# Will this change to a Trainium2 kernel pass its check?

The kernel runs 3 model parts in a row (gemma, jetmoe, whisper) on the 8 cores of one Trainium2 chip. It is written with Tile and Bass and kept as a source tree under src/, which a build step joins into one file. The check builds it, runs it in the instruction-level simulator with the race detector on, and compares the outputs with a reference. The source before the change passes.

## The change

~~~diff
--- a/src/common/plan.py
+++ b/src/common/plan.py
@@ -28,7 +28,6 @@
     },
 )
 _ALL = {"const": (_end(_GEMMA, "gates"), 1568)}
-_GEMMA["own"] = (_GEMMA["h2"][0] + 6144, 2304)
 _GEMMA["w1_down"] = (_GEMMA["w1"][0], 8064)
 _GEMMA["rows"] = (_GEMMA["w2"][0], 18432)
 _GEMMA["mine"] = (_end(_GEMMA, "rows"), 4736)
@@ -86,12 +85,11 @@
         "v": 3,
         "q": (4, 5),
         "rot": 7,
-        "scores": (6, 0),
+        "scores": 6,
         "pT": 1,
         "mix": 7,
         "g_a2": 0,
-        "g_m2": 4,
-        "g_m": 5,
+        "g_m2": 2,
         "y": (2, 3),
         "row_y": 1,
         "row_x": 7,
--- a/src/common/stream.py
+++ b/src/common/stream.py
@@ -16,9 +16,7 @@
 def as_row(ap):
     return ap.rearrange("(o n) -> o n", o=1)
 def in_steps(tile, src, step):
-    n = tile.shape[1]
-    cuts = [slice(i, min(i + step, n)) for i in range(0, n, step)]
-    return Load([tile], [(tile[:, cut], src[:, cut]) for cut in cuts])
+    return Load([tile], [(tile[:, i : i + step], src[:, i : i + step]) for i in range(0, tile.shape[1], step)])
 def whole(tile, src):
     return Load([tile], [(tile[:], src)])
 class Stream:
--- a/src/gemma/attention.py
+++ b/src/gemma/attention.py
@@ -14,7 +14,7 @@
     first = max(t - 2, 0)
     keys = list(range(first, t + 1))
     n = P * len(keys)
-    s = k.map.bank("scores", [P, n], turn=t)
+    s = k.map.bank("scores", [P, n])
     for u in sorted({j // 2 for j in keys}):
         mine = [j for j in keys if j // 2 == u]
         lo, count = mine[0], len(mine)
@@ -29,7 +29,6 @@
     nc.vector.tensor_tensor_reduce(
         out=th, in0=th, in1=mask, scale=-CAP, scalar=BIG, op0=ALU.add, op1=ALU.min, accum_out=st[:, 0:1]
     )
-    yield
     exponentials(nc, p, th, st[:, 0:1], -1.0, st[:, 1:2])
     divide_rows(nc, p, st[:, 1:2], st[:, 2:3])
     yield
--- a/src/gemma/config.py
+++ b/src/gemma/config.py
@@ -1,4 +1,4 @@
-from src.common.types import EIGHT, N_CORES, P
+from src.common.types import EIGHT, N_CORES
 T = 512
 NT = 4
 D = 2304
@@ -14,11 +14,6 @@
 SCORE = 0.0625 / CAP
 NEG = -1.0e30
 BIG = 3.0e38
-TURNED = [(slice(144 * j, 144 * j + P), slice(144 * j + P, 144 * j + 144)) for j in range(2)]
-def by_feature(ap, j):
-    return ap.rearrange("p (i s j) -> p i s j", s=9, j=2)[:, :, :, j]
-def by_turned(ap, j):
-    return ap[:, 144 * j : 144 * j + 144].rearrange("p (s i) -> p i s", s=9)
 def input_shard_spec():
     return {
         "w_q": (None, EIGHT),
--- a/src/gemma/down.py
+++ b/src/gemma/down.py
@@ -3,7 +3,7 @@
 from src.common.matmul import accumulate, scaled_sum
 from src.common.norms import square_sum
 from src.common.types import ALU, P, SP
-from src.gemma.config import COLS, D, NG, ROOT_D, by_feature, by_turned
+from src.gemma.config import COLS, D, NG, ROOT_D
 from src.gemma.oproj import scale
 ORDER = [(r, g, j) for some in (range(6), (6, 7)) for g in range(NG) for r in some for j in range(3)]
 def down(k, t):
@@ -17,10 +17,9 @@
     square_sum(nc, y[:], k.mine[t][:, 2:3], k.junk[:], ROOT_D)
     nc.vector.tensor_tensor(out=k.y2[t % 2][:], in0=y[:], in1=k.g_m2[:], op=ALU.mult)
 def output_columns(k, t):
-    own, r = k.own[t], scale(k, t, "z")
-    for j in range(2):
-        scaled_sum(k.nc, by_feature(own[:], j), by_feature(k.y2[t % 2][:], j), r, by_turned(k.x1[:, t, :], j))
-    k.ex_out.everyone(k.out_all[t][:], own[:], **slots(1)).wait()
+    own = k.x1[:, t, :]
+    scaled_sum(k.nc, own, k.y2[t % 2][:], scale(k, t, "z"), own)
+    k.ex_out.everyone(k.out_all[t][:], own, **slots(1)).wait()
 def store(k, tiles):
     moves = []
     for t in tiles:
--- a/src/gemma/loads.py
+++ b/src/gemma/loads.py
@@ -1,13 +1,18 @@
+import concourse.bass as bass
 from src.common.stream import Load, as_row, by_partition, by_tile, in_steps, whole
-from src.common.types import P
-from src.gemma.config import COLS, D, KD
-def load_gains(k):
-    ins = k.ins
-    small = [(k.ga_raw[:], by_partition(ins["g_a"])), (k.gm_raw[:], as_row(ins["g_m"]))]
-    small += [(k.g2_raw[:, i], as_row(ins[name])) for i, name in enumerate(("g_a2", "g_m2"))]
-    k.stream.aside(k.nc.scalar, small)
-def rest(k, name):
-    return whole(k.w_rest[name], by_partition(k.ins[name])[:, 16:KD])
+from src.common.types import N_CORES, P
+from src.gemma.config import COLS, D
+def load_gain(k):
+    k.stream.aside(k.nc.scalar, [(k.ga_raw[:], by_partition(k.ins["g_a"]))])
+def load_columns(k):
+    mine = bass.ds(k.index.on(k.nc.scalar) * COLS, COLS)
+    k.stream.aside(k.nc.scalar, [(k.xs[:], by_tile(k.ins["x"])[:, :, mine])])
+def rest(k, which):
+    w, pieces = k.w_rest[which], []
+    for r in range(N_CORES):
+        rows = k.ins[which][COLS * r + 256 : COLS * (r + 1), :].rearrange("(i j) c -> i j c", j=2)
+        pieces += [(w[16 * r : 16 * r + 16, j, :], rows[:, j, :]) for j in range(2)]
+    return Load([w], pieces)
 def load_attention(k):
     ins = k.ins
     def by_row(tile, name, step):
@@ -16,20 +21,29 @@
         rows = ins["x"][P * t : P * t + P, :]
         return Load([k.x[t]], [(k.x[t][:, c : c + 768], rows[:, c : c + 768]) for c in range(0, D, 768)])
     tables = [(k.rot_raw[:, i], by_tile(ins[name])) for i, name in enumerate(("cos", "sin"))]
-    wk, wv, wq = by_row(k.wk, "w_k", 6), by_row(k.wv, "w_v", 6), by_row(k.wq, "w_q", 3)
+    small = [(k.g2_raw[:, i], as_row(ins[name])) for i, name in enumerate(("g_a2", "g_m2"))]
+    small.append((k.gm_raw[:], by_partition(ins["g_m"][0:256])))
+    small.append((k.gr_raw[:], ins["g_m"][256:288].rearrange("(i j) -> i j", j=2)))
+    wk, wv, wq = by_row(k.wk, "w_k", 6), by_row(k.wv, "w_v", 6), by_row(k.wq, "w_q", 6)
     wo = in_steps(k.wo, by_tile(ins["w_o"]), 2)
-    loads = [x(0), x(1), wk, Load([k.rot_raw], tables), wv, x(2), x(3), wq, wo]
+    loads = [x(0), x(1), wk, Load([k.rot_raw], tables), wv, x(2), x(3)]
+    loads += [Load([k.g2_raw, k.gm_raw, k.gr_raw], small), wq, wo]
     names = ("w_gate", "w_up")
     loads += [*(main_rows(k, name, 0, 2) for name in names), *(rest(k, name) for name in names)]
     k.stream.section("gemma_first", loads, window=[(8, 8)])
 def main_rows(k, name, g, step):
-    return in_steps(k.w_all[name, g], by_partition(k.ins[name])[:, 0:16, 384 * g : 384 * (g + 1)], step)
+    w = k.w_all[name, g]
+    dst = w[:].rearrange("p (R j) c -> p R j c", j=2)
+    src = k.ins[name].rearrange("(R q) c -> R q c", q=COLS)[:, 0:256, 384 * g : 384 * (g + 1)]
+    src = src.rearrange("R (p j) c -> p R j c", j=2)
+    cuts = [(slice(r, r + step), j) for r in range(0, N_CORES, step) for j in range(2)]
+    return Load([w], [(dst[:, rs, j, :], src[:, rs, j, :]) for rs, j in cuts])
 def load_gate_up(k, g, after):
     k.map.free(f"w{g}")
     for name in ("w_gate", "w_up"):
         k.w_all[name, g] = k.map.tile(f"w{g}", f"{name}{g}", [P, 16, 384])
-    loads = [main_rows(k, name, g, 2) for name in ("w_gate", "w_up")]
-    k.stream.section(f"gemma_gate_up{g}", loads, after=after, window=[(0, 5)])
+    loads = [main_rows(k, name, g, 4) for name in ("w_gate", "w_up")]
+    k.stream.section(f"gemma_gate_up{g}", loads, after=after, window=[(0, 4)])
 def load_down(k, region, count, old=None):
     k.map.free(old or region)
     rows = k.ins["w_down"].rearrange("(n i p) c -> n p i c", p=P, i=2)
--- a/src/gemma/oproj.py
+++ b/src/gemma/oproj.py
@@ -1,11 +1,9 @@
-import concourse.bass as bass
-from src.common.exchange import stacked
+from src.common.exchange import slots, stacked
 from src.common.matmul import accumulate_in_steps, copy, evacuate_scaled, scaled_sum, turn
 from src.common.norms import rsqrt_of_rows, share_as_rows, square_sum
-from src.common.registers import by_core
 from src.common.spread import diagonal, sum_rows
 from src.common.types import ALU, BF16, DVE, N_CORES, P
-from src.gemma.config import COLS, EPS, ROOT_D, TURNED, by_feature, by_turned
+from src.gemma.config import COLS, EPS, ROOT_D
 def landed_rows(t):
     return slice(32 * t, 32 * t + 2 * N_CORES)
 def share(k, t, n):
@@ -23,25 +21,21 @@
 def scale(k, t, n):
     i, ones = 2 * "yxz".index(n), k.const.ones[landed_rows(t), 0:1]
     return rsqrt_of_rows(k, "sum_" + n, k.rows[n][landed_rows(t), :], ones, EPS, k.r[t][:, i : i + 2])
-def column_register(k):
-    k.column = by_core(k, DVE, k.nc.vector, dict(column=lambda rank: COLS * rank))["column"]
 def residual(k, t):
     r = scale(k, t, "y")
-    yield
-    x = k.x[t][:, bass.ds(k.column, COLS)]
-    for j in range(2):
-        scaled_sum(k.nc, by_turned(k.x1[:, t, :], j), by_feature(k.yg[t][:], j), r, by_feature(x, j))
+    scaled_sum(k.nc, k.x1[:, t, :], k.yg[t][:], r, k.xs[:, t, :])
     yield
     square_sum(k.nc, k.x1[:, t, :], k.mine[t][:, 1:2], k.junk[:], ROOT_D)
 def mlp_input(k, t):
     nc, x1 = k.nc, k.x1[:, t, :]
+    main, rest = (x1[:, cols].rearrange("p (m j) -> p j m", j=2) for cols in (slice(0, 256), slice(256, 288)))
     ps = k.map.bank("x1T", [P, 4, P], BF16)
-    turn(nc, k.const.ident, [(ps[:, j, :], x1[:, main]) for j, (main, _) in enumerate(TURNED)])
-    turn(nc, k.const.ident, [(ps[0:16, 2 + j, :], x1[:, rest]) for j, (_, rest) in enumerate(TURNED)])
+    turn(nc, k.const.ident, [(ps[:, j, :], main[:, j, :]) for j in range(2)])
+    turn(nc, k.const.ident, [(ps[0:16, 2 + j, :], rest[:, j, :]) for j in range(2)])
     a, b = k.x1T[t]
     evacuate_scaled(nc, DVE, a[:], ps[:, 0:2, :], k.gm[:])
-    how = dict(repeat="R (s i) j q -> S (R i) (s j) q", sizes=dict(i=16, j=2))
-    k.ex.everyone(k.h_main[t][:], a[:], **how).wait()
+    landing = k.h_main[t][:].rearrange("p (R j) q -> p R j q", j=2)
+    k.ex.everyone(landing, a[:], **slots(2)).wait()
     k.last_x1T = evacuate_scaled(nc, DVE, b[:], ps[0:16, 2:4, :], k.gr[:])
     k.ex.everyone(k.h_rest[t][:], b[:], **stacked(2)).wait()
 def mlp_scale(k, t):
--- a/src/gemma/order_attention.py
+++ b/src/gemma/order_attention.py
@@ -2,25 +2,24 @@
 from src.common.types import ACT, DVE, P
 from src.gemma.attention import attend, make_mask
 from src.gemma.config import KD, NT
-from src.gemma.loads import load_attention, load_gains, load_gate_up
-from src.gemma.oproj import column_register, mlp_input, output_projection, residual, share
+from src.gemma.loads import load_attention, load_columns, load_gain, load_gate_up
+from src.gemma.oproj import mlp_input, output_projection, residual, share
 from src.gemma.plan import open_early, place_attention, place_loads, place_mlp
 from src.gemma.qkv import (
-    input_scale, input_stats, load_tables, make_gain, make_row_gain, make_turned_gain, project_k, project_q, project_v, rotary_tables,
+    input_scale, input_stats, load_tables, make_gain, make_row_gain, project_k, project_q, project_v, rotary_tables,
     rotate_k, transpose_x,
 )
 def begin(k):
     place_loads(k)
     place_attention(k)
     place_mlp(k)
-    load_gains(k)
+    load_gain(k)
     open_early(k)
     load_attention(k)
     k.const.make_ones()
     load_tables(k)
     k.index.on(k.nc.scalar)
     k.warm = Warm(k, make_zeros(k, "w2"))
-    column_register(k)
     k.warm(9, 7)
     k.const.make_identity()
     make_mask(k)
@@ -46,71 +45,61 @@
     transpose_x(k, 3, (2,), ACT)
     input_stats(k, 2)
     input_stats(k, 3)
+    load_columns(k)
     run(project_k(k, 1))
-    run(rotate_k(k, 0))
+    rotate_k(k, 0)
     input_scale(k, 1)
     run(project_v(k, 1))
     run(k.rot1, 1)
 def gains(k):
     k.g_a2 = make_row_gain(k, "work", "g_a2", 0)
     k.g_m2 = make_row_gain(k, "keep", "g_m2", 1)
-    make_turned_gain(k)
+    k.gm = make_gain(k, "work", "gm", k.gm_raw[:], [P, 2])
+    k.gr = make_gain(k, "work", "gr", k.gr_raw[:], [16, 2])
 def attention(k):
     q0, q1, q2, q3 = (project_q(k, t) for t in range(NT))
-    a0, a1, k.a2, k.a3 = (attend(k, t) for t in range(NT))
-    k1 = rotate_k(k, 1)
+    a0, a1, a2, k.a3 = (attend(k, t) for t in range(NT))
     run(q0)
-    run(q1, 1)
     run(k.rot1)
+    gains(k)
     run(q1, 1)
     run(a0, 1)
-    run(q1, 2)
+    run(q1)
     run(a0, 1)
     run(q2, 1)
-    run(a0, 1)
-    run(q1)
-    run(q2, 1)
+    run(a1, 1)
     run(a0)
-    run(q2, 1)
+    rotate_k(k, 1)
+    run(q2)
     run(a1, 1)
-    run(k1, 1)
-    run(q2, 1)
-    run(a1, 1)
-    run(k1)
-    run(q2, 1)
-    run(q3, 3)
-    run(a1, 1)
-    run(q2)
-    run(q3, 1)
+    run(q3, 2)
     run(a1)
+    run(a2, 1)
     run(q3)
-    run(k.a2, 1)
+    run(a2, 1)
     run(k.a3, 1)
-    run(k.a2, 2)
-    run(k.a3, 1)
+    run(a2)
 def output(k):
     o0, o1, o2, k.o3 = (output_projection(k, t) for t in range(NT))
     r0, r1, *k.residuals = (residual(k, t) for t in range(NT))
     run(o0, 1)
-    run(k.a2)
     run(k.a3, 1)
     run(o0, 2)
     run(k.a3)
     share(k, 0, "y")
-    gains(k)
     run(o0)
     run(o1, 3)
     k.warm(3, 5)
     share(k, 1, "y")
     run(o1)
-    k.warm(4, 5)
-    run(r0, 2)
+    run(r0, 1)
     run(o2, 1)
     mlp_input(k, 0)
     run(r0)
     run(o2, 2)
-    run(r1, 2)
+    k.warm(2, 5)
     share(k, 2, "y")
+    run(r1, 1)
     run(o2)
     run(k.o3, 1)
     mlp_input(k, 1)
@@ -118,7 +107,6 @@
     run(r1)
     share(k, 0, "x")
     run(k.o3, 2)
-    k.warm(4, 5)
 def attention_half(k):
     for part in (begin, project, attention, output):
         part(k)
--- a/src/gemma/order_mlp.py
+++ b/src/gemma/order_mlp.py
@@ -7,6 +7,7 @@
 from src.gemma.plan import place_hidden
 def first_units(k):
     k.hid = {}
+    place_hidden(k, range(3))
     s0, s1, s2, s3 = (mlp_scale(k, t) for t in range(NT))
     u0, u1, u2, u3 = (gate_up(k, 0, t, t) for t in range(NT))
     r2, r3 = k.residuals
@@ -14,39 +15,38 @@
     share(k, 3, "y")
     run(k.o3)
     share(k, 1, "x")
-    run(r2, 2)
+    run(r2, 1)
     run(u0, 1)
     mlp_input(k, 2)
     run(r2)
     run(s0, 1)
     run(u0, 1)
-    run(r3, 2)
+    share(k, 2, "x")
+    run(r3)
     run(s0)
     run(u0)
-    run(u1, 1)
+    run(u1, 2)
+    share(k, 3, "x")
     mlp_input(k, 3)
-    run(r3)
-    share(k, 2, "x")
-    run(u1, 1)
     run(s1, 1)
     run(u1, 1)
-    share(k, 3, "x")
     run(s1)
     run(u1)
-    run(u2, 2)
+    run(u2, 3)
     run(s2, 1)
-    run(u2, 1)
-    place_hidden(k, range(NT))
+    place_hidden(k, (3,))
     k.ex.settle()
     k.ex_hid = k.net.open(k.hid.values(), sends=12, lanes=5)
     load_gate_up(k, 2, None)
     load_down(k, "wo", 8)
+    send_hidden(k, 0, 0, 0)
+    send_hidden(k, 0, 1, 1)
     run(u3, 1)
     run(s2)
     run(u2)
+    send_hidden(k, 0, 2, 2)
+    run(u3, 1)
     run(s3, 1)
-    for t in range(3):
-        send_hidden(k, 0, t, t)
     run(u3, 1)
     run(s3)
     run(u3)
@@ -86,5 +86,5 @@
     share(k, NT - 1, "z")
 def end(k):
     k.ex_out.settle()
-    k.map.free("keep", "mine", "own")
+    k.map.free("keep", "mine")
 
--- a/src/gemma/plan.py
+++ b/src/gemma/plan.py
@@ -10,8 +10,10 @@
     k.wk = m.tile("hid2", "wk", [P, KD, P])
     k.wv = m.tile("hid2", "wv", [P, KD, P])
     k.wo = m.tile("wo", "wo", [P, 16, COLS])
+    k.xs = m.tile("work", "xs", [P, NT, COLS])
     k.g2_raw = m.tile("w1", "g2_raw", [1, 2, COLS])
-    k.gm_raw, k.gm_row = (m.tile("w1", name, [1, COLS]) for name in ("gm_raw", "gm_row"))
+    k.gm_raw = m.tile("work", "gm_raw", [P, 2])
+    k.gr_raw = m.tile("work", "gr_raw", [16, 2])
     k.w_all, k.w_rest, k.w_down = {}, {}, []
     for name in ("w_gate", "w_up"):
         k.w_rest[name] = m.tile("wr", f"{name}_rest", [P, 2, FC])
@@ -72,6 +74,5 @@
     k.row["z"], k.rows["z"] = (m.tile("mine", name, [P, P]) for name in ("row_z", "rows_z"))
     k.parts["z"] = [m.tile("mine", f"parts_z{t}", [P, 2]) for t in range(NT)]
     k.out_all = [m.tile("rows", f"out{t}", [P, N_CORES, COLS]) for t in range(NT)]
-    k.own = [m.tile("own", f"own{t}", [P, COLS]) for t in range(NT)]
     k.ex_out = k.net.open([k.rows["z"], *k.out_all], sends=8, lanes=8)
 
--- a/src/gemma/qkv.py
+++ b/src/gemma/qkv.py
@@ -1,9 +1,8 @@
-from src.common.matmul import accumulate, accumulate_in_steps, copy, evacuate_scaled, product, turn
+from src.common.matmul import accumulate, accumulate_in_steps, copy, evacuate_scaled, turn
 from src.common.norms import rsqrt, square_sum
-from src.common.order import run
 from src.common.spread import spread_row
 from src.common.types import ACT, AF, ALU, BF16, DVE, F32, P
-from src.gemma.config import COLS, EPS, KD, ROOT_D, TURNED, by_feature, by_turned
+from src.gemma.config import COLS, EPS, KD, ROOT_D
 def load_tables(k):
     k.nc.scalar.activation(out=k.junk[:, 0:1], in_=k.const.ones32[:, 0:1], func=AF.Exp)
 def make_gain(k, region, name, raw, shape):
@@ -14,14 +13,6 @@
     ps = k.map.bank(name, [P, COLS])
     spread_row(k, ps[:], k.g2_raw[:, i, :])
     return make_gain(k, region, name, ps[:], [P, COLS])
-def make_turned_gain(k):
-    row, ps = k.gm_row, k.map.bank("g_m", [P, 4])
-    for j, (main, rest) in enumerate(TURNED):
-        copy(k.nc, DVE, by_turned(row[:], j), by_feature(k.gm_raw[:], j))
-        product(k.nc, ps[:, j : j + 1], row[:, main], k.const.ident[0:1, 0:1])
-        product(k.nc, ps[0:16, 2 + j : 3 + j], row[:, rest], k.const.ident[0:1, 0:1])
-    k.gm = make_gain(k, "work", "gm", ps[:, 0:2], [P, 2])
-    k.gr = make_gain(k, "work", "gr", ps[0:16, 2:4], [16, 2])
 def input_stats(k, t):
     square_sum(k.nc, k.x[t][:], k.sx[:, t : t + 1], k.junk_x[:], ROOT_D)
 def input_scale(k, u):
@@ -55,11 +46,10 @@
     tokens = slice(P * (t % 2), P * (t % 2) + P)
     for h in range(2):
         pairs = [(k.wq[:, kk, P * h : P * h + P], k.xT[t // 2][:, kk, tokens]) for kk in range(KD)]
-        yield from accumulate_in_steps(k.nc, ps[:, h, :], pairs, (8, 17))
+        yield from accumulate_in_steps(k.nc, ps[:, h, :], pairs, (8, 17) if h == 0 else (8,))
     raw = k.q_raw[t % 2]
     copy(k.nc, ACT, raw[:], ps[:])
-    yield
-    run(rotate(k, k.qT[t][:], raw[:], slice(P * t, P * t + P), k.tmp_q))
+    rotate(k, k.qT[t][:], raw[:], slice(P * t, P * t + P), k.tmp_q)
 def rotary_tables(k, u):
     nc = k.nc
     for i in range(2):
@@ -79,8 +69,7 @@
     nc.vector.tensor_tensor(out=a, in0=raw, in1=k.cs[:, 0:1, cols].to_broadcast(shape), op=ALU.mult)
     for h in range(2):
         nc.vector.tensor_tensor(out=b[:, h, :], in0=raw[:, 1 - h, :], in1=k.cs[:, 1 + h, cols], op=ALU.mult)
-    yield
     nc.vector.tensor_tensor(out=out, in0=a, in1=b, op=ALU.add)
 def rotate_k(k, u):
-    return rotate(k, k.kT[u][:], k.k_raw[u][:], slice(256 * u, 256 * u + 256), k.tmp_k)
+    rotate(k, k.kT[u][:], k.k_raw[u][:], slice(256 * u, 256 * u + 256), k.tmp_k)
 
~~~

## Review

The diff removes the own region from src/common/plan.py, adds the tiles xs, gm_raw and gr_raw to the work region, and changes the banks of scores, g_m2 and g_m. This look asks which offsets and sizes the regions work, keep, mine, rows, w1 and the removed own have.

~~~text
$ cat -n src/common/plan.py | sed -n '1,75p'
1	SBUF_BYTES = 212_832
2	BANK_BYTES = 2048
3	N_BANKS = 8
4	def _stack(base, sizes):
5	    spans = {}
6	    for name, size in sizes.items():
7	        spans[name] = (base, size)
8	        base += size
9	    return spans
10	def _end(spans, name):
11	    return sum(spans[name])
12	_GEMMA = _stack(
13	    0,
14	    {
15	        "hid0": 18432,
16	        "hid1": 18432,
17	        "hid2": 18432,
18	        "hid3": 18432,
19	        "wo": 9216,
20	        "h2": 18432,
21	        "wr": 9216,
22	        "w0": 24576,
23	        "w1": 24576,
24	        "w2": 24576,
25	        "work": 22400,
26	        "keep": 4288,
27	        "gates": 256,
28	    },
29	)
30	_ALL = {"const": (_end(_GEMMA, "gates"), 1568)}
31	_GEMMA["own"] = (_GEMMA["h2"][0] + 6144, 2304)
32	_GEMMA["w1_down"] = (_GEMMA["w1"][0], 8064)
33	_GEMMA["rows"] = (_GEMMA["w2"][0], 18432)
34	_GEMMA["mine"] = (_end(_GEMMA, "rows"), 4736)
35	def _slots(*places):
36	    spans = [(_GEMMA[name][0] + offset + 8192 * i, 8192) for name, offset, count in places for i in range(count)]
37	    return {f"slot{i}": span for i, span in enumerate(spans)}
38	_JETMOE = {
39	    **_slots(("w1", 8064, 2), ("wr", 0, 1), ("hid0", 0, 2), ("hid1", 0, 2), ("hid2", 0, 2), ("hid3", 0, 2)),
40	    "shared": (_GEMMA["work"][0], 16896),
41	    "early": (_GEMMA["work"][0] + 16896, 5504),
42	    "gates": _GEMMA["gates"],
43	    "route": (_GEMMA["h2"][0], 4512),
44	    "hidden": (_GEMMA["h2"][0], 3200),
45	    "zeros": (_GEMMA["wr"][0] + 8192, 1024),
46	    "hs_all": (_GEMMA["hid3"][0] + 16384, 11264),
47	    "arrive": (_GEMMA["h2"][0], 8192),
48	    "near": (_GEMMA["h2"][0] + 8192, 10240),
49	    "xT": (_GEMMA["w0"][0], 16384),
50	    "routed": (_GEMMA["w0"][0], 16384),
51	    "rows": (_GEMMA["w0"][0] + 16384, 16256),
52	    "sg": (_GEMMA["rows"][0], 14784),
53	    "temp": (_GEMMA["mine"][0], 3584),
54	    "keep": _GEMMA["keep"],
55	    "send": (_GEMMA["work"][0], 8192),
56	    "dense_a": (_GEMMA["hid3"][0] + 16384, 11264),
57	    "dense_b": (_GEMMA["rows"][0], 11264),
58	    "dense_w": (_GEMMA["h2"][0], 18432),
59	}
60	def _on(name, offset, size):
61	    return (_JETMOE[name][0] + offset, size)
62	_WHISPER = {
63	    "x": (_end(_JETMOE, "temp"), 2560),
64	    "load1": _on("sg", 0, 18432),
65	    "load2": _on("hs_all", 0, 11264),
66	    "load3": _on("shared", 8192, 8704),
67	    "keep": _on("keep", 0, 4288),
68	    "temp": _on("temp", 0, 3584),
69	    "w_mid": _on("slot5", 0, 18432),
70	    "w_up": _on("slot7", 0, 18432),
71	    "w_down": _on("slot3", 0, 18432),
72	    "memT": _on("slot9", 0, 16384),
73	    "kv": _on("routed", 0, 16384),
74	    "land": _on("slot0", 0, 16384),
75	    "small": _on("slot2", 0, 8192),
~~~

Lines 12-34 give work 22400 bytes and keep 4288 bytes, put own inside h2 at 6144 and rows on w2; they do not show how overlapping regions are kept apart. From the hunk at line 86 of the same file, this look asks which other names share the banks 6, 0, 2, 4 and 5 that scores, g_m2 and g_m move between.

~~~text
$ cat -n src/common/plan.py | sed -n '76,150p'
76	    "residual": _on("early", 0, 5504),
77	    "late1": _on("rows", 0, 12288),
78	    "residual2": _on("rows", 12288, 3968),
79	    "late2": _on("arrive", 0, 8192),
80	}
81	PLAN = {"all": _ALL, "gemma": _GEMMA, "jetmoe": _JETMOE, "whisper": _WHISPER}
82	BANKS = {
83	    "gemma": {
84	        "xT": (0, 1, 6),
85	        "k": 2,
86	        "v": 3,
87	        "q": (4, 5),
88	        "rot": 7,
89	        "scores": (6, 0),
90	        "pT": 1,
91	        "mix": 7,
92	        "g_a2": 0,
93	        "g_m2": 4,
94	        "g_m": 5,
95	        "y": (2, 3),
96	        "row_y": 1,
97	        "row_x": 7,
98	        "row_z": 0,
99	        "sum_y": 0,
100	        "sum_x": 6,
101	        "sum_z": 0,
102	        "x1T": 0,
103	        "r2": 6,
104	        "w_gate": (4, 2),
105	        "w_up": (5, 3),
106	        "w_gate_section": (0, 2, 4),
107	        "w_up_section": (1, 3, 5),
108	        "y2": (6, 7),
109	    },
110	    "jetmoe": {
111	        "route": 5,
112	        "weigh": 4,
113	        "all": tuple(range(N_BANKS)),
114	        "x_turned": (6, 0),
115	        "shared": (0, 0, 6, 0),
116	        "shared_turned": (6, 7),
117	        "shared_rows": (6, 7),
118	        "gathered": (1, 2, 3, 4, 5, 7),
119	        "dense": (1, 2, 3, 6),
120	        "cut": ({"vector": 0, "scalar": 1}, {"vector": 2, "scalar": 3}, {"vector": 4}, {"scalar": 5}),
121	        "turned": ((6, 7), (6, 7), (6, 7), (6, 7)),
122	        "sums": ({"vector": 0, "scalar": 1}, {"vector": 2, "scalar": 3}, {"vector": 2}, {"scalar": 3}),
123	    },
124	    "whisper": {
125	        "hT": (7, 5),
126	        "x_own": 4,
127	        "qk": 6,
128	        "v": 7,
129	        "qkT": 5,
130	        "qkcT": 7,
131	        "self_scores": (6, 5, 7),
132	        "self_pT": 6,
133	        "self_mix": 5,
134	        "memT": (0, 1),
135	        "kv": (2, 3, 4),
136	        "kv_last": (6, 7),
137	        "columns": (5, 6),
138	        "gram": 7,
139	        "cq_rows": 0,
140	        "cq_gb": 5,
141	        "cq": 7,
142	        "cqT": 7,
143	        "cqcT": 5,
144	        "cross_scores": (0, 3),
145	        "cross_pT": (0, 1, 3, 4),
146	        "norm": 0,
147	        "cross_mix": (2, 5),
148	        "up_rows": (0, 1),
149	        "upgb": 4,
150	        "x2T": 7,
~~~

The region table at lines 12-34 of src/common/plan.py still leaves open which tiles lie in each region. From the hunks at lines 10 and 72 of src/gemma/plan.py, this look asks which tiles work, keep, mine, h2, hid2, rows and w1 hold, and when each is placed, so that the new xs, gm_raw and gr_raw can be counted.

~~~text
$ cat -n src/gemma/plan.py | sed -n '1,78p'
1	from src.common.arena import Space
2	from src.common.types import F32, N_CORES, P
3	from src.gemma.config import COLS, D, FC, HD, KD, NG, NT, T
4	def place_loads(k):
5	    m: Space = k.map
6	    k.ga_raw = m.tile("work", "ga_raw", [P, KD])
7	    k.rot_raw = m.tile("w1", "rot_raw", [P, 2, NT, P])
8	    k.x = [m.tile("hid0", f"x{t}", [P, D]) for t in range(NT)]
9	    k.wq = m.tile("hid2", "wq", [P, KD, HD])
10	    k.wk = m.tile("hid2", "wk", [P, KD, P])
11	    k.wv = m.tile("hid2", "wv", [P, KD, P])
12	    k.wo = m.tile("wo", "wo", [P, 16, COLS])
13	    k.g2_raw = m.tile("w1", "g2_raw", [1, 2, COLS])
14	    k.gm_raw, k.gm_row = (m.tile("w1", name, [1, COLS]) for name in ("gm_raw", "gm_row"))
15	    k.w_all, k.w_rest, k.w_down = {}, {}, []
16	    for name in ("w_gate", "w_up"):
17	        k.w_rest[name] = m.tile("wr", f"{name}_rest", [P, 2, FC])
18	        k.w_all[name, 0] = m.tile("w0", f"{name}0", [P, 16, 384])
19	def place_attention(k):
20	    m = k.map
21	    k.xT = [m.tile("hid1", f"xT{u}", [P, KD, 256]) for u in range(2)]
22	    k.mixT = [m.tile("hid3", f"mixT{t}", [P, N_CORES, 2, P]) for t in range(NT)]
23	    k.cs = m.tile("w1", "cs", [P, 3, T])
24	    k.rot = m.tile("w1", "rot", [P, 2, NT, P])
25	    k.k_mine = [m.tile("w2", f"k_mine{u}", [P, 256]) for u in range(2)]
26	    k.v_mine = [m.tile("w2", f"v_mine{u}", [P, 2, P]) for u in range(2)]
27	    k.k_raw = [m.tile("w1", f"k_raw{u}", [P, 2, 256]) for u in range(2)]
28	    k.kT = [m.tile("w1", f"kT{u}", [P, 2, 256]) for u in range(2)]
29	    k.v = [m.tile("w1", f"v{u}", [P, 2, 2, P]) for u in range(2)]
30	    k.tmp_k = [m.tile("w1", f"tmp_k{i}", [P, 2, 256]) for i in range(2)]
31	    k.tmp_q = [m.tile("w1", f"tmp_q{i}", [P, 2, P]) for i in range(2)]
32	    k.q_raw = [m.tile("w1", f"q_raw{i}", [P, 2, P]) for i in range(2)]
33	    k.qT = [m.tile("w2", f"qT{t}", [P, 2, P]) for t in range(NT)]
34	    k.mix = [m.tile("w2", f"mix{t}", [P, 2, P]) for t in range(NT)]
35	    k.att = [
36	        m.tiles("w2", [(f"th{i}", [P, 384], F32), (f"p{i}", [P, 384]), (f"pT{i}", [P, 384])])
37	        | m.tiles("work", [(f"st{i}", [P, 8], F32)])
38	        for i in range(2)
39	    ]
40	    k.yg = [m.tile("w2", f"yg{t}", [P, COLS], F32) for t in range(NT)]
41	    k.junk = m.tile("keep", "junk", [P, COLS])
42	    k.junk_x = m.tile("w2", "junk_x", [P, D])
43	    k.sx, k.sx_eps, k.ra = (m.tile("work", name, [P, NT], F32) for name in ("sx", "sx_eps", "ra"))
44	def place_mlp(k):
45	    m = k.map
46	    k.h_main = [m.tile("h2", f"h_main{t}", [P, 16, P]) for t in range(NT)]
47	    k.h_rest = [m.tile("h2", f"h_rest{t}", [P, 2, P]) for t in range(NT)]
48	    k.row = {n: m.tile("work", f"row_{n}", [P, P]) for n in "yx"}
49	    k.rows = {n: m.tile("work", f"rows_{n}", [P, P]) for n in "yx"}
50	    k.parts = {n: [m.tile("work", f"parts_{n}{t}", [P, 2]) for t in range(NT)] for n in "yx"}
51	    k.mine = [m.tile("keep", f"mine{t}", [P, 8], F32) for t in range(NT)]
52	    k.r = [m.tile("keep", f"roots{t}", [P, 8], F32) for t in range(NT)]
53	    k.x1 = m.tile("keep", "x1_mine", [P, NT, COLS])
54	    k.x1T = [(m.tile("work", f"x1T{t}", [P, 2, P]), m.tile("work", f"x1r{t}", [16, 2, P])) for t in range(NT)]
55	    k.r2 = m.tile("work", "r2", [P, NT, P], F32)
56	    k.diag = m.tile("work", "diag", [P, P], F32)
57	    k.gate = m.tile("work", "gate", [P, 3, P], F32)
58	    k.gelu = [m.tile("work", f"gelu{i}", [P, 3, P]) for i in range(2)]
59	    k.up = [m.tile("work", f"up{i}", [P, 3, P]) for i in range(2)]
60	    k.hid_mine = [m.tile("work", f"hid_mine{i}", [P, 3, P]) for i in range(5)]
61	def open_early(k):
62	    landing = [*k.k_raw, *k.v, *k.mixT, *k.rows.values(), *k.h_main, *k.h_rest]
63	    k.ex = k.net.open(landing, sends=24, lanes=6)
64	def place_hidden(k, tiles):
65	    for t in tiles:
66	        k.map.free(f"hid{t}")
67	        k.hid.update({(t, g): k.map.tile(f"hid{t}", f"hid{t}{g}", [P, N_CORES, 3, P]) for g in range(NG)})
68	def place_output(k):
69	    m = k.map
70	    m.free("h2", "w2", "wr")
71	    k.y2 = [m.tile("mine", f"y2_{i}", [P, COLS], F32) for i in range(2)]
72	    k.row["z"], k.rows["z"] = (m.tile("mine", name, [P, P]) for name in ("row_z", "rows_z"))
73	    k.parts["z"] = [m.tile("mine", f"parts_z{t}", [P, 2]) for t in range(NT)]
74	    k.out_all = [m.tile("rows", f"out{t}", [P, N_CORES, COLS]) for t in range(NT)]
75	    k.own = [m.tile("own", f"own{t}", [P, COLS]) for t in range(NT)]
76	    k.ex_out = k.net.open([k.rows["z"], *k.out_all], sends=8, lanes=8)
~~~

The lines show x in hid0, wq, wk and wv in hid2, x1 in keep, and landing tiles opened for exchanges. Hazards: bank 6 or 2 shared, hid0-hid2 replaced sooner, x1 sent in place, lane counts under a new send order. How does src/common/exchange.py, imported in src/gemma/oproj.py, define slots, stacked, everyone and open, and how are lanes counted?

~~~text
$ cat -n src/common/exchange.py | sed -n '1,80p'
1	import concourse.bass as bass
2	from concourse.kernels.custom_comms import collective
3	from src.common.topology import Topology
4	from src.common.types import ALL, ALU, POOL, as_ap
5	RING = 42
6	EVERY_PAIR = 16
7	def _dims(n):
8	    return " ".join("abcd"[:n])
9	def slots(n):
10	    return dict(repeat=f"R p {_dims(n)} -> S p R {_dims(n)}")
11	def stacked(n):
12	    return dict(repeat=f"R p {_dims(n)} -> S (R p) {_dims(n)}")
13	def dealt(n):
14	    return dict(rearrange=f"R (S p) {_dims(n)} -> S (R p) {_dims(n)}")
15	class Arrival:
16	    def __init__(self, block, slot, count, landing):
17	        self.block, self.slot, self.count, self.landing = block, slot, count, landing
18	    def wait(self):
19	        self.block.cc.wait_inc(self.slot, self.count, acquire=self.landing)
20	class Exchange:
21	    STREAMS = 4
22	    def __init__(self, tc):
23	        self.tc, self.nc = tc, tc.nc
24	        self.topology = Topology(tc)
25	        self.opened = 0
26	    def open(self, outs, sends, lanes, ledger=False):
27	        block = Block(self, f"stream{self.opened % self.STREAMS}", outs, sends, lanes, ledger, first=not self.opened)
28	        self.opened += 1
29	        return block
30	    def sum_to_owners(self, parts, mine):
31	        collective(self.tc, "ReduceScatter", ALU.add, ALL, ins=[parts], outs=[mine])
32	class Block:
33	    def __init__(self, net, stream, outs, sends, lanes, ledger, first):
34	        self.net, self.nc, self.ledger = net, net.nc, ledger
35	        n = RING if first else sends + lanes
36	        self.block = net.tc.collective(
37	            replica_groups=ALL, shared_outs=[as_ap(o) for o in outs], sems=n, stream=stream
38	        )
39	        self.cc = self.block.__enter__()
40	        slots = list(self.cc.sems)[n - sends - lanes :]
41	        self.arrivals, self.lanes = slots[:sends], slots[sends:]
42	        self.unread = []
43	        self.unread_by_root = []
44	    @property
45	    def last_send(self):
46	        return self.cc.last_trigger
47	    def _sent(self):
48	        if self.block is not None:
49	            self.block.__exit__(None, None, None)
50	            self.block = None
51	    def _lane(self):
52	        if self.ledger:
53	            return self.lanes[0]
54	        lane = self.lanes.pop(0)
55	        self.lanes.append(lane)
56	        while any(u[0] is lane for u in self.unread):
57	            self._settle_oldest()
58	        return lane
59	    def everyone(self, dst, src, tracked=False, **pattern):
60	        slot, how = self.arrivals.pop(0), {}
61	        if not tracked:
62	            lane = how["local_sem"] = self._lane()
63	            self.unread.append((lane, self.nc.gpsimd.remote_dma_broadcast_local_sem_inc, [src]))
64	        count = self.cc.remote_dma_broadcast_einops(dst, src, remote_sem=slot, **how, **pattern)
65	        self._sent()
66	        return Arrival(self, slot, count, [dst])
67	    def both(self, piece):
68	        return self.swap(lambda parity: [(flip, [piece(parity)]) for flip in (1, 0)])
69	    def swap(self, moves):
70	        slot, lane, topology = self.arrivals.pop(0), self._lane(), self.net.topology
71	        for arm, rank in topology.arms(POOL):
72	            chosen, transfers = moves(rank % 2), []
73	            for n, (flip, pieces) in enumerate(chosen):
74	                peer = topology.peer(arm, rank ^ flip).pa
75	                to = [([src], [bass.Dst(dst, rid=peer.rid, pnc=peer.pnc, write_sem=slot.sem)]) for dst, src in pieces]
76	                mask = topology.share(arm, rank ^ flip, n, len(chosen))
77	                copy = dict(pieces=to, alu_op=bass.HOSTGEN_ALU_COPY)
78	                transfers.append(bass.RemoteDMATransfer(dma_engine_mask=mask, **copy))
79	            self.cc.remote_dma_fused(transfers, local_sem=lane)
80	        every = [piece for parity in range(2) for _, pieces in moves(parity) for piece in pieces]
~~~

The lines read so far leave open in which order the sends, hidden placements and frees run. From the hunks of src/gemma/order_mlp.py, this look asks what the old first_units does, what stands after run(u3), and where load_gate_up and send_hidden run.

~~~text
$ cat -n src/gemma/order_mlp.py | sed -n '1,80p'
1	from src.common.order import run
2	from src.gemma.config import NT
3	from src.gemma.down import down, output_columns
4	from src.gemma.loads import load_down, load_gate_up
5	from src.gemma.mlp import gate_up, gate_up_pipeline, send_hidden
6	from src.gemma.oproj import mlp_input, mlp_scale, share
7	from src.gemma.plan import place_hidden
8	def first_units(k):
9	    k.hid = {}
10	    s0, s1, s2, s3 = (mlp_scale(k, t) for t in range(NT))
11	    u0, u1, u2, u3 = (gate_up(k, 0, t, t) for t in range(NT))
12	    r2, r3 = k.residuals
13	    run(u0, 1)
14	    share(k, 3, "y")
15	    run(k.o3)
16	    share(k, 1, "x")
17	    run(r2, 2)
18	    run(u0, 1)
19	    mlp_input(k, 2)
20	    run(r2)
21	    run(s0, 1)
22	    run(u0, 1)
23	    run(r3, 2)
24	    run(s0)
25	    run(u0)
26	    run(u1, 1)
27	    mlp_input(k, 3)
28	    run(r3)
29	    share(k, 2, "x")
30	    run(u1, 1)
31	    run(s1, 1)
32	    run(u1, 1)
33	    share(k, 3, "x")
34	    run(s1)
35	    run(u1)
36	    run(u2, 2)
37	    run(s2, 1)
38	    run(u2, 1)
39	    place_hidden(k, range(NT))
40	    k.ex.settle()
41	    k.ex_hid = k.net.open(k.hid.values(), sends=12, lanes=5)
42	    load_gate_up(k, 2, None)
43	    load_down(k, "wo", 8)
44	    run(u3, 1)
45	    run(s2)
46	    run(u2)
47	    run(s3, 1)
48	    for t in range(3):
49	        send_hidden(k, 0, t, t)
50	    run(u3, 1)
51	    run(s3)
52	    run(u3)
53	    send_hidden(k, 0, 3, 3)
54	def other_units(k, g):
55	    if g == 1:
56	        load_down(k, "w0", 21)
57	    for t in range(NT):
58	        n = NT * g + t
59	        if n >= len(k.hid_mine):
60	            k.ex_hid.release(k.hid_mine[n % len(k.hid_mine)])
61	        gate_up_pipeline(k, g, t, n)
62	        send_hidden(k, g, t, n)
63	    if g == 1:
64	        load_down(k, "w1_down", 7, "w1")
65	def down_tile(k, t, between=None):
66	    steps = down(k, t)
67	    run(steps, 1)
68	    if t:
69	        share(k, t - 1, "z")
70	    if t == 3:
71	        output_columns(k, 1)
72	    if between:
73	        between()
74	    run(steps, 1)
75	    if t == 2:
76	        output_columns(k, 0)
77	    run(steps)
78	    if t == 0:
79	        k.ex_hid.settle()
80	        k.ex.settle()
~~~

The lines read so far leave open when g2_raw and the other tiles of w1 are read. From the hunks of src/gemma/order_attention.py, this look asks in what order the projections, the K and V sends, the rotary tables and the gains stand.

~~~text
$ cat -n src/gemma/order_attention.py | sed -n '1,80p'
1	from src.common.order import Warm, make_zeros, run
2	from src.common.types import ACT, DVE, P
3	from src.gemma.attention import attend, make_mask
4	from src.gemma.config import KD, NT
5	from src.gemma.loads import load_attention, load_gains, load_gate_up
6	from src.gemma.oproj import column_register, mlp_input, output_projection, residual, share
7	from src.gemma.plan import open_early, place_attention, place_loads, place_mlp
8	from src.gemma.qkv import (
9	    input_scale, input_stats, load_tables, make_gain, make_row_gain, make_turned_gain, project_k, project_q, project_v, rotary_tables,
10	    rotate_k, transpose_x,
11	)
12	def begin(k):
13	    place_loads(k)
14	    place_attention(k)
15	    place_mlp(k)
16	    load_gains(k)
17	    open_early(k)
18	    load_attention(k)
19	    k.const.make_ones()
20	    load_tables(k)
21	    k.index.on(k.nc.scalar)
22	    k.warm = Warm(k, make_zeros(k, "w2"))
23	    column_register(k)
24	    k.warm(9, 7)
25	    k.const.make_identity()
26	    make_mask(k)
27	    k.index.on(k.nc.gpsimd)
28	    k.ga = make_gain(k, "work", "ga", k.ga_raw[:], [P, KD])
29	    k.const.make_identity32()
30	def project(k):
31	    transpose_x(k, 0, range(3), DVE)
32	    input_stats(k, 0)
33	    k.warm(4, 4)
34	    transpose_x(k, 1, (0, 1), DVE)
35	    transpose_x(k, 1, (2,), ACT)
36	    input_stats(k, 1)
37	    input_scale(k, 0)
38	    run(project_k(k, 0))
39	    rot0, k.rot1 = rotary_tables(k, 0), rotary_tables(k, 1)
40	    run(rot0, 1)
41	    run(project_v(k, 0))
42	    transpose_x(k, 2, (0, 1), DVE)
43	    transpose_x(k, 2, (2,), ACT)
44	    run(rot0)
45	    transpose_x(k, 3, (0, 1), DVE)
46	    transpose_x(k, 3, (2,), ACT)
47	    input_stats(k, 2)
48	    input_stats(k, 3)
49	    run(project_k(k, 1))
50	    run(rotate_k(k, 0))
51	    input_scale(k, 1)
52	    run(project_v(k, 1))
53	    run(k.rot1, 1)
54	def gains(k):
55	    k.g_a2 = make_row_gain(k, "work", "g_a2", 0)
56	    k.g_m2 = make_row_gain(k, "keep", "g_m2", 1)
57	    make_turned_gain(k)
58	def attention(k):
59	    q0, q1, q2, q3 = (project_q(k, t) for t in range(NT))
60	    a0, a1, k.a2, k.a3 = (attend(k, t) for t in range(NT))
61	    k1 = rotate_k(k, 1)
62	    run(q0)
63	    run(q1, 1)
64	    run(k.rot1)
65	    run(q1, 1)
66	    run(a0, 1)
67	    run(q1, 2)
68	    run(a0, 1)
69	    run(q2, 1)
70	    run(a0, 1)
71	    run(q1)
72	    run(q2, 1)
73	    run(a0)
74	    run(q2, 1)
75	    run(a1, 1)
76	    run(k1, 1)
77	    run(q2, 1)
78	    run(a1, 1)
79	    run(k1)
80	    run(q2, 1)
~~~

Tile places are known from src/gemma/plan.py, not the readers and writers inside the projections. From the hunks of src/gemma/qkv.py, this look asks which engines use the q, rot and gain banks.

~~~text
$ cat -n src/gemma/qkv.py | sed -n '1,80p'
1	from src.common.matmul import accumulate, accumulate_in_steps, copy, evacuate_scaled, product, turn
2	from src.common.norms import rsqrt, square_sum
3	from src.common.order import run
4	from src.common.spread import spread_row
5	from src.common.types import ACT, AF, ALU, BF16, DVE, F32, P
6	from src.gemma.config import COLS, EPS, KD, ROOT_D, TURNED, by_feature, by_turned
7	def load_tables(k):
8	    k.nc.scalar.activation(out=k.junk[:, 0:1], in_=k.const.ones32[:, 0:1], func=AF.Exp)
9	def make_gain(k, region, name, raw, shape):
10	    gain = k.map.tile(region, name, shape, F32)
11	    k.nc.vector.tensor_scalar_add(gain[:], raw, 1.0)
12	    return gain
13	def make_row_gain(k, region, name, i):
14	    ps = k.map.bank(name, [P, COLS])
15	    spread_row(k, ps[:], k.g2_raw[:, i, :])
16	    return make_gain(k, region, name, ps[:], [P, COLS])
17	def make_turned_gain(k):
18	    row, ps = k.gm_row, k.map.bank("g_m", [P, 4])
19	    for j, (main, rest) in enumerate(TURNED):
20	        copy(k.nc, DVE, by_turned(row[:], j), by_feature(k.gm_raw[:], j))
21	        product(k.nc, ps[:, j : j + 1], row[:, main], k.const.ident[0:1, 0:1])
22	        product(k.nc, ps[0:16, 2 + j : 3 + j], row[:, rest], k.const.ident[0:1, 0:1])
23	    k.gm = make_gain(k, "work", "gm", ps[:, 0:2], [P, 2])
24	    k.gr = make_gain(k, "work", "gr", ps[0:16, 2:4], [16, 2])
25	def input_stats(k, t):
26	    square_sum(k.nc, k.x[t][:], k.sx[:, t : t + 1], k.junk_x[:], ROOT_D)
27	def input_scale(k, u):
28	    two = slice(2 * u, 2 * u + 2)
29	    k.nc.gpsimd.tensor_scalar_add(k.sx_eps[:, two], k.sx[:, two], EPS)
30	    rsqrt(k, k.ra[:, two], k.sx_eps[:, two])
31	def transpose_x(k, t, groups, engine):
32	    src = k.x[t][:].rearrange("p (m k) -> p k m", k=KD)
33	    xT, cols = k.xT[t // 2], slice(P * (t % 2), P * (t % 2) + P)
34	    for g in groups:
35	        ps = k.map.bank("xT", [P, 6, P], BF16, turn=g)
36	        turn(k.nc, k.const.ident, [(ps[:, j, :], src[:, 6 * g + j, :]) for j in range(6)])
37	        six = slice(6 * g, 6 * g + 6)
38	        evacuate_scaled(k.nc, engine, xT[:, six, cols], ps[:], k.ga[:, six])
39	def project_k(k, u):
40	    ps = k.map.bank("k", [P, 256])
41	    yield from accumulate_in_steps(k.nc, ps[:], [(k.wk[:, kk, :], k.xT[u][:, kk, :]) for kk in range(KD)], (8,))
42	    copy(k.nc, DVE, k.k_mine[u][:], ps[:])
43	    k.ex.both(lambda parity: (k.k_raw[u][:, parity, :], k.k_mine[u][:])).wait()
44	def project_v(k, u):
45	    ps = k.map.bank("v", [P, 2, P])
46	    for i in range(2):
47	        tokens = slice(P * i, P * i + P)
48	        accumulate(k.nc, ps[:, i, :], [(k.xT[u][:, kk, tokens], k.wv[:, kk, :]) for kk in range(KD)])
49	        if i == 0:
50	            yield
51	    evacuate_scaled(k.nc, ACT, k.v_mine[u][:], ps[:], k.ra[:, 2 * u : 2 * u + 2])
52	    k.ex.both(lambda parity: (k.v[u][:, parity, :, :], k.v_mine[u][:])).wait()
53	def project_q(k, t):
54	    ps = k.map.bank("q", [P, 2, P], turn=t)
55	    tokens = slice(P * (t % 2), P * (t % 2) + P)
56	    for h in range(2):
57	        pairs = [(k.wq[:, kk, P * h : P * h + P], k.xT[t // 2][:, kk, tokens]) for kk in range(KD)]
58	        yield from accumulate_in_steps(k.nc, ps[:, h, :], pairs, (8, 17))
59	    raw = k.q_raw[t % 2]
60	    copy(k.nc, ACT, raw[:], ps[:])
61	    yield
62	    run(rotate(k, k.qT[t][:], raw[:], slice(P * t, P * t + P), k.tmp_q))
63	def rotary_tables(k, u):
64	    nc = k.nc
65	    for i in range(2):
66	        for t in (2 * u, 2 * u + 1):
67	            nc.vector.tensor_scalar_mul(k.rot[:, i, t, :], k.rot_raw[:, i, t, :], k.ra[:, t : t + 1])
68	    yield
69	    ps = k.map.bank("rot", [P, 2, 256], BF16)
70	    moves = [(ps[:, i, P * t : P * t + P], k.rot[:, i, 2 * u + t, :]) for i in range(2) for t in range(2)]
71	    turn(nc, k.const.ident, moves)
72	    cols = slice(256 * u, 256 * u + 256)
73	    copy(nc, DVE, k.cs[:, 0, cols], ps[:, 0, :])
74	    copy(nc, DVE, k.cs[:, 2, cols], ps[:, 1, :])
75	    nc.vector.tensor_scalar_mul(k.cs[:, 1, cols], ps[:, 1, :], -1.0)
76	def rotate(k, out, raw, cols, tmp):
77	    nc, shape = k.nc, list(raw.shape)
78	    a, b = tmp[0][:], tmp[1][:]
79	    nc.vector.tensor_tensor(out=a, in0=raw, in1=k.cs[:, 0:1, cols].to_broadcast(shape), op=ALU.mult)
80	    for h in range(2):
~~~

The lines show rotate and the projections spelled as generators, and everyone, when not tracked, keeping each source on an unread list by lane; step counts in accumulate_in_steps stay open. From the hunk of src/common/stream.py and the new load lists, this look asks how section, window and aside order and bound the DMA pieces, and how by_partition maps a 256-element gain.

~~~text
$ cat -n src/common/stream.py | sed -n '1,80p'
1	from dataclasses import dataclass
2	from src.common.order import start_after
3	from src.common.steps import critical
4	from src.common.types import P
5	N_SEMS = 24
6	@dataclass
7	class Load:
8	    tiles: list
9	    pieces: list
10	def by_partition(ap):
11	    rest = " ".join("abc"[: len(ap.shape) - 1])
12	    return ap.rearrange(f"(p k) {rest} -> p k {rest}", p=P)
13	def by_tile(ap):
14	    rest = " ".join("abc"[: len(ap.shape) - 1])
15	    return ap.rearrange(f"(t p) {rest} -> p t {rest}", p=P)
16	def as_row(ap):
17	    return ap.rearrange("(o n) -> o n", o=1)
18	def in_steps(tile, src, step):
19	    n = tile.shape[1]
20	    cuts = [slice(i, min(i + step, n)) for i in range(0, n, step)]
21	    return Load([tile], [(tile[:, cut], src[:, cut]) for cut in cuts])
22	def whole(tile, src):
23	    return Load([tile], [(tile[:], src)])
24	class Stream:
25	    def __init__(self, tc, sems):
26	        self.tc, self.nc, self.sems = tc, tc.nc, sems
27	        self.turns = sems.many("load", N_SEMS)
28	        self.began = sems.one("stream_began")
29	        self.turn = 0
30	    def _listed(self, load, counts, done):
31	        for dst, src in load.pieces:
32	            sem = self.turns[self.turn % N_SEMS]
33	            self.turn += 1
34	            counts[sem] = counts.get(sem, 0) + 16
35	            done.setdefault((sem, counts[sem]), []).extend(load.tiles)
36	            yield sem, counts[sem], dst, src
37	    def section(self, name, loads, after=None, window=()):
38	        done, queue = self.listed(loads)
39	        with critical(self, name, done) as section:
40	            if after is not None:
41	                start_after(self.tc, section, after)
42	            if (self.began, 1) in done:
43	                self.nc.sync.nop().then_inc(self.began, 1)
44	            self.issue(queue, window)
45	    def listed(self, loads):
46	        counts, done, queue = {}, {}, []
47	        for load in loads:
48	            if isinstance(load, Load):
49	                queue.extend(self._listed(load, counts, done))
50	            else:
51	                done.setdefault((self.began, 1), []).extend(load.listed())
52	                queue.append(load)
53	        return done, queue
54	    def issue(self, queue, window):
55	        sync, landed = self.nc.sync, []
56	        for item in queue:
57	            if not isinstance(item, tuple):
58	                item.load(sync)
59	                continue
60	            sem, value, dst, src = item
61	            in_flight = [n for first, n in window if len(landed) >= max(first, n)]
62	            if in_flight:
63	                sync.wait_ge(*landed[-in_flight[-1]])
64	            if len(landed) >= N_SEMS:
65	                sync.wait_ge(*landed[-N_SEMS])
66	            sync.dma_start(out=dst, in_=src).then_inc(sem, 16)
67	            landed.append((sem, value))
68	    def behind(self, pieces, earlier):
69	        for n, (dst, src) in enumerate(pieces):
70	            load = self.nc.sync.dma_start(out=dst, in_=src)
71	            if n == 0:
72	                start_after(self.tc, load.ins, earlier)
73	    def aside(self, engine, pieces):
74	        for dst, src in pieces:
75	            engine.dma_start(out=dst, in_=src)
~~~

The lines of src/common/stream.py show pieces rotating over 24 load semaphores with a bounded window, and by_partition mapping element 2p+j to partition p, which fits g_m[0:256]; section's critical lies elsewhere. From everyone in src/common/exchange.py: what do settle and release emit for an unread source?

~~~text
$ cat -n src/common/exchange.py | sed -n '80,135p'
80	        every = [piece for parity in range(2) for _, pieces in moves(parity) for piece in pieces]
81	        self._sent()
82	        self.unread.append((lane, EVERY_PAIR, [src for _, src in every]))
83	        return Arrival(self, slot, EVERY_PAIR, [dst for dst, _ in every])
84	    def root(self, place, src, landing, tracked=False):
85	        slot, lane, topology = self.arrivals.pop(0), None if tracked else self._lane(), self.net.topology
86	        self.unread_by_root += [] if tracked else [(lane, src)]
87	        for arm, rank in topology.arms(POOL):
88	            if not rank:
89	                self.cc.wait_inc(slot, topology.root_increments, acquire=landing)
90	                continue
91	            root, mask = topology.peer(arm, 0).pa, topology.engines(arm, 0)
92	            how = {} if tracked else {"local_sem": lane}
93	            self.cc.remote_dma(
94	                place(rank), src, remote_sem=slot, pid=root.pnc, routing_id=root.rid, dma_engine_mask=mask, **how
95	            )
96	        self._sent()
97	    def settle_root(self):
98	        for arm, rank in self.net.topology.arms(POOL):
99	            if rank:
100	                count = self.net.topology.engines(arm, 0).bit_count()
101	                for sent_on, source in self.unread_by_root:
102	                    self.cc.wait_inc(sent_on, count, acquire_for_writing=[source])
103	    def _settle_oldest(self):
104	        lane, count, sources = self.unread.pop(0)
105	        self.cc.wait_inc(lane, count, acquire_for_writing=sources, block_collective=True)
106	    def release(self, tile):
107	        name = tile[:].tensor.name
108	        while any(src.tensor.name == name for u in self.unread for src in u[2]):
109	            self._settle_oldest()
110	    def settle(self):
111	        if self.ledger:
112	            total, sources = sum(u[1] for u in self.unread), [src for u in self.unread for src in u[2]]
113	            self.unread = [(self.lanes[0], total, sources)]
114	        while self.unread:
115	            self._settle_oldest()
~~~

The lines show settle waiting on a lane with the source acquired for writing; whether an earlier write to another slice of x1 is blocked is not shown. The diff sends x1[:, t, :] and later writes another slice of the same tile, before ex_out.settle. Which library files define wait_inc and acquire_for_writing?

~~~text
$ grep -rnE 'acquire_for_writing|def (wait_inc|remote_dma_broadcast_einops|_?overlap\w*|\w*release_for\w*)|local_sem is None|local_sem is not None|block_collective' lib/concourse
(library or docs, not printed)
~~~

The grep pointed to lib/concourse/tile.py lines 727-806 for wait_inc and the holding of writers, but did not show whether a tile or its bytes are held. _settle_oldest in src/common/exchange.py passes the sent source, here x1's slice, as acquire_for_writing. Does wait_inc there give later writers a wait by byte range or by whole tile?

~~~text
$ cat -n lib/concourse/tile.py | sed -n '727,806p'
(library or docs, not printed)
~~~

Lines 737-755 of lib/concourse/tile.py say that writes which this core makes later to a buffer named in acquire_for_writing (one that peers, or its own local_sem sends, read) are held, and mention shared SBUF write blocks for acquire; they did not show whole-tile holding. Still open: scaled_sum writing its own addend, in_steps without the clamp, alignment in work, leftover users of removed names. Which calls and accesses does src/ hold for these, and does share send slices of one row tile?

~~~text
$ grep -rnE '(^|[^_])in_steps\(|scaled_sum\(|scalar_tensor_tensor|k\.column|k\.own|gemma.config import.*(TURNED|by_)|gm_row|align|ALIGN|k\.row\[|\.x1\[' src
src/jetmoe/dispatch.py:48:        done = k.nc.vector.scalar_tensor_tensor(
src/jetmoe/route.py:47:    nc.vector.scalar_tensor_tensor(k.pos1[:], pos[:], 1.0, k.mask[:], ALU.add, ALU.mult)
src/jetmoe/route.py:66:    k.own_before = tile("route", "own_before", [P, OWN], BF16)
src/jetmoe/route.py:67:    copy(nc, DVE, k.own_before[:], sums[:, 1:2].to_broadcast([P, OWN]))
src/jetmoe/shared.py:19:        return nc.vector.scalar_tensor_tensor(out, up, rs, by_block(sg[:]), ALU.mult, ALU.mult)
src/jetmoe/combine.py:10:    for i, (lhsT, rhs) in enumerate(((k.own_before[:], k.total[:]), (k.lower[0:OWN, 0:OWN], k.mask_own[:]))):
src/jetmoe/combine.py:13:    k.own_pos = k.map.tile("route", "own_pos", [OWN, 2, E], F32)
src/jetmoe/combine.py:14:    copy(k.nc, DVE, k.own_pos[:].rearrange("m a e -> m (a e)"), k.route_ps[0:OWN, 32 : 32 + 2 * E])
src/jetmoe/combine.py:18:    nc.vector.tensor_scalar(ext[:], k.own_pos[:, 0, :], float(CAP - WIN), 0.0, ALU.subtract, ALU.max)
src/jetmoe/combine.py:19:    nc.vector.tensor_tensor(loc[:], k.own_pos[:, 1, :], ext[:], ALU.add)
src/jetmoe/combine.py:20:    nc.vector.scalar_tensor_tensor(r1[:], loc[:], 1.0, k.mask_own[:], ALU.add, ALU.mult)
src/whisper/cross_attn.py:30:    scaled_sum(nc, tmp[:], k.cq_gb[:, 0, :], nmean, ps[:])
src/whisper/cross_attn.py:31:    scaled_sum(nc, k.cq[:], tmp[:], rstd, k.cq_gb[:, 1, :])
src/whisper/prologue.py:67:        return lambda: copy(nc, DVE, k.own[:], ps[:])
src/whisper/mlp.py:28:        scaled_sum(nc, k.pre[:, m, :], k.spread3[:, 0, :], k.upGB[:, m, 0:1], ups[m][:])
src/whisper/plan.py:31:    k.own = m.tile("keep", "own", [80, 2, 7], F32)
src/whisper/columns.py:11:                out=out[:, m, :], in0=in_[:, m, :], scalar1=k.own[:, m, n : n + 1], scalar2=None, op0=op
src/whisper/columns.py:19:    return res, scaled, k.own[:, :, gain], final
src/whisper/columns.py:33:        scaled_sum(nc, half[:, m, :], yps[m][:], gain[:, m : m + 1], scaled[:, m, :])
src/gemma/down.py:6:from src.gemma.config import COLS, D, NG, ROOT_D, by_feature, by_turned
src/gemma/down.py:20:    own, r = k.own[t], scale(k, t, "z")
src/gemma/down.py:22:        scaled_sum(k.nc, by_feature(own[:], j), by_feature(k.y2[t % 2][:], j), r, by_turned(k.x1[:, t, :], j))
src/gemma/plan.py:14:    k.gm_raw, k.gm_row = (m.tile("w1", name, [1, COLS]) for name in ("gm_raw", "gm_row"))
src/gemma/plan.py:72:    k.row["z"], k.rows["z"] = (m.tile("mine", name, [P, P]) for name in ("row_z", "rows_z"))
src/gemma/plan.py:75:    k.own = [m.tile("own", f"own{t}", [P, COLS]) for t in range(NT)]
src/gemma/loads.py:14:        return in_steps(tile, by_partition(ins[name]), step)
src/gemma/loads.py:20:    wo = in_steps(k.wo, by_tile(ins["w_o"]), 2)
src/gemma/loads.py:26:    return in_steps(k.w_all[name, g], by_partition(k.ins[name])[:, 0:16, 384 * g : 384 * (g + 1)], step)
src/gemma/qkv.py:6:from src.gemma.config import COLS, EPS, KD, ROOT_D, TURNED, by_feature, by_turned
src/gemma/qkv.py:18:    row, ps = k.gm_row, k.map.bank("g_m", [P, 4])
src/gemma/oproj.py:8:from src.gemma.config import COLS, EPS, ROOT_D, TURNED, by_feature, by_turned
src/gemma/oproj.py:13:    rows, landing = k.row[n][32 * t : 32 * t + 2, :], k.rows[n][landed_rows(t), :]
src/gemma/oproj.py:27:    k.column = by_core(k, DVE, k.nc.vector, dict(column=lambda rank: COLS * rank))["column"]
src/gemma/oproj.py:31:    x = k.x[t][:, bass.ds(k.column, COLS)]
src/gemma/oproj.py:33:        scaled_sum(k.nc, by_turned(k.x1[:, t, :], j), by_feature(k.yg[t][:], j), r, by_feature(x, j))
src/gemma/oproj.py:35:    square_sum(k.nc, k.x1[:, t, :], k.mine[t][:, 1:2], k.junk[:], ROOT_D)
src/gemma/oproj.py:37:    nc, x1 = k.nc, k.x1[:, t, :]
src/common/arena.py:4:_ALIGN = 32
src/common/arena.py:9:    return -(-size // _ALIGN) * _ALIGN
src/common/arena.py:20:            assert start % _ALIGN == 0 and start + size <= SBUF_BYTES, key
(46 lines in all)
~~~

The lines show share sending slices of one row tile, 32-byte alignment, and in_steps calls in src/gemma/loads.py; the list was cut at 40 of 46, so the body of scaled_sum and the definitions in src/common were not shown. Holding by bytes or by tile also stays unread. The question for the run is whether any of these open points stops the kernel.

## Verdict

1. The change restores natural feature order, reads the residual from xs instead of x, writes and sends the output in x1, moves gains and banks, and reorders steps.
2. Layout: core R's feature 288R+2p+j lands at partition p, slot 2R+j; main_rows loads that weight row. The rest, 288R+256+2i+j, uses partition 16R+i on both sides. by_partition (stream.py 10-12) gives the gain the same order.
3. Memory: the diff of gemma/plan.py puts xs, gm_raw and gr_raw in work; alignment is 32 (arena.py line 4). x1 stays in keep until after ex_out.settle in the diff. Fit in work is likely, not fully summed.
4. Banks: g_m2 joins k on bank 2 after project_k's copy (qkv.py 42); the single scores bank likely is read before the next attend starts. attention.py was not read, so this stays open.
5. Order: hid0-2 are placed after the projections, and residual no longer reads x. ex_hid opens after ex.settle as before. Each x share follows its residual, each mlp_input the step of its residual that writes x1.
6. Heaviest risk: writing x1[:, t+1] while x1[:, t] is being sent. A write that this core makes later into a buffer named in acquire_for_writing of wait_inc is held (tile.py 742-745), and share sends slices of one row tile (oproj.py 13). Tracking by bytes is likely, not proven; scaled_sum in place also stays open. Both likely come out clean.

Forecast: passes.

## The check

~~~text
tile_stack_gemma_jetmoe_whisper_b.py: 50 modules, 3280 lines
Relative error of output 0 in the simulator: 7.878e-03
Relative error of output 1 in the simulator: 8.922e-03
Relative error of output 2 in the simulator: 1.004e-02
1 passed
~~~

## What the pass rests on

The run answered that no open point stops the kernel: it passed with errors near 1e-2. The diff's new hazard was that x1 is both result and send source, one slice for each tile, with ex_out.settle only at the end. Which writes of x1 and which sends from it stand in src/gemma/down.py now, and is any wait between them?

~~~text
$ cat -n src/gemma/down.py | sed -n '1,45p'
1	from src.common.exchange import slots
2	from src.common.handover import store_on_root
3	from src.common.matmul import accumulate, scaled_sum
4	from src.common.norms import square_sum
5	from src.common.types import ALU, P, SP
6	from src.gemma.config import COLS, D, NG, ROOT_D
7	from src.gemma.oproj import scale
8	ORDER = [(r, g, j) for some in (range(6), (6, 7)) for g in range(NG) for r in some for j in range(3)]
9	def down(k, t):
10	    nc, y = k.nc, k.map.bank("y2", [P, COLS], turn=t)
11	    pairs = [(k.hid[t, g][:, r, j, :], k.w_down[9 * r + 3 * g + j]) for r, g, j in ORDER]
12	    half = len(pairs) // 2
13	    k.half_product = accumulate(nc, y[:], pairs[:half], last=False)
14	    yield
15	    k.last_product = accumulate(nc, y[:], pairs[half:], first=False)
16	    yield
17	    square_sum(nc, y[:], k.mine[t][:, 2:3], k.junk[:], ROOT_D)
18	    nc.vector.tensor_tensor(out=k.y2[t % 2][:], in0=y[:], in1=k.g_m2[:], op=ALU.mult)
19	def output_columns(k, t):
20	    own = k.x1[:, t, :]
21	    scaled_sum(k.nc, own, k.y2[t % 2][:], scale(k, t, "z"), own)
22	    k.ex_out.everyone(k.out_all[t][:], own, **slots(1)).wait()
23	def store(k, tiles):
24	    moves = []
25	    for t in tiles:
26	        rows, out = k.out_all[t][:].rearrange("p r c -> p (r c)"), k.out[P * t : P * t + P, :]
27	        moves += [(out[:, c : c + 768], rows[:, c : c + 768]) for c in range(0, D, 768)]
28	    store_on_root(k, {SP: moves})
~~~

Lines 19-22 of src/gemma/down.py write x1[:, t, :] and send the same slice, with no release or settle between tiles. The earlier grep pointed to lib/concourse/open_sends.py, near line 656. Do the lines there on sources of sends not yet waited out speak of build errors or of overlapping bytes?

~~~text
$ grep -rnE 'raise |class \w+|def |overlap|still reading|local_sem|source' lib/concourse/open_sends.py
(library or docs, not printed)
~~~

The frees in down_tile of src/gemma/order_mlp.py are still unread here. How do down_tile and end order output_columns, the z shares and ex_out.settle, and what stands between two output_columns of different tiles?

~~~text
$ cat -n src/gemma/order_mlp.py | sed -n '62,90p'
62	        send_hidden(k, g, t, n)
63	    if g == 1:
64	        load_down(k, "w1_down", 7, "w1")
65	def down_tile(k, t, between=None):
66	    steps = down(k, t)
67	    run(steps, 1)
68	    if t:
69	        share(k, t - 1, "z")
70	    if t == 3:
71	        output_columns(k, 1)
72	    if between:
73	        between()
74	    run(steps, 1)
75	    if t == 2:
76	        output_columns(k, 0)
77	    run(steps)
78	    if t == 0:
79	        k.ex_hid.settle()
80	        k.ex.settle()
81	        k.map.free("work")
82	    k.map.free(f"hid{t}")
83	    if t == NT - 1:
84	        k.map.free("wo", "w0", "w1_down")
85	def last_share(k):
86	    share(k, NT - 1, "z")
87	def end(k):
88	    k.ex_out.settle()
89	    k.map.free("keep", "mine")
~~~

The order in src/gemma/order_mlp.py puts output_columns(0) at t == 2, output_columns(1) at t == 3, and ex_out.settle in end, so no settle is shown between them; the grep pointed to line 2 of lib/concourse/open_sends.py for sends that may still be reading. What does its opening text, lines 1-46, say is refused at the build?

~~~text
$ cat -n lib/concourse/open_sends.py | sed -n '1,46p'
(library or docs, not printed)
~~~

Lines 1-6 of lib/concourse/open_sends.py concern resets of the descriptor rings and do not mention overlapping sources. They leave open how writes into a source are judged; src/gemma/down.py lines 20-22 rely on a separate slice of x1 for each tile. Does the run need those separate slices?

The output of each tile is written to its own slice of x1 and sent from there, with ex_out.settle only in end. The separate slices keep the vector write of one tile away from a send that may still be reading an earlier tile. If every tile writes slice 0 instead, while the addend stays x1[:, t, :], the arithmetic stays the same in program order, but the write for tile 1 meets the unfinished send of tile 0, so the race detector should report a data race.

~~~diff
--- a/src/gemma/down.py
+++ b/src/gemma/down.py
@@ -17,8 +17,8 @@
     square_sum(nc, y[:], k.mine[t][:, 2:3], k.junk[:], ROOT_D)
     nc.vector.tensor_tensor(out=k.y2[t % 2][:], in0=y[:], in1=k.g_m2[:], op=ALU.mult)
 def output_columns(k, t):
-    own = k.x1[:, t, :]
-    scaled_sum(k.nc, own, k.y2[t % 2][:], scale(k, t, "z"), own)
+    own = k.x1[:, 0, :]
+    scaled_sum(k.nc, own, k.y2[t % 2][:], scale(k, t, "z"), k.x1[:, t, :])
     k.ex_out.everyone(k.out_all[t][:], own, **slots(1)).wait()
 def store(k, tiles):
     moves = []
~~~

The build likely accepts the kernel, and the race detector should stop the run with a RaceCondition on x1_mine between the vector write of a later tile and the remote send that reads slice 0.

~~~text
tile_stack_gemma_jetmoe_whisper_b.py: 50 modules, 3280 lines
E   concourse.bass_interp.WorkerRaceCondition: Worker process crashed during simulation: 1 (exit code 1), 2 (exit code 1), 3 (exit code 1), 4 (exit code 1), 7 (exit code 1)
E   Worker 1 raised bass_rust.RaceCondition: Single-core race (core 0)
E   WRITE(gemma_x1_mine_197) without proper synchronization with prior op READ(gemma_x1_mine_197) that updates collective_27_88 to 32, but this WRITE only waited on collective_27_88 >= 16. The prior op reads the source of core 0's remote-DMA group 41: 6 of 8 directions arrived; core 0 semaphore 145: arrival value 18, this WRITE is ordered after 16; core 3 semaphore 145: arrival value 22, this WRITE is ordered after 16; core 1 semaphore 145: arrival value 20, this WRITE is ordered after 16; core 6 semaphore 145: arrival value 22, this WRITE is ordered after 16; core 4 semaphore 145: arrival value 20, this WRITE is ordered after 16; core 2 semaphore 145: arrival value 20, this WRITE is ordered after 16 (semaphore values counted in increments since the start of the program).
E   Prior Instruction I-3944 :  PL RemoteDMABroadcastHostgenTriggerAnt wait:S[DVE_88]>=164 out=[dt.bfloat16@gemma_out0_3577_set:[[2304, 128], [1, 2304]]] in=[dt.bfloat16@gemma_x1_mine_197_set:[[1152, 128], [1, 288]]] contiguous_bytes=576 remote_sem=145 remote_sem_name=collective_19_88 local_sem_update=SyncUpdate(sync_type='semaphore', id=153, ant_name='collective_27_88', update_mode='sem-add-imm', update_value=16, update_reg=None) src_stride_d=0 src_stride_i=262144 src_stride_j=0 dst_stride_s=576 dst_stride_i=262144 dst_stride_j=0 dim_i=128 dim_j=1 dst_shared=False cce=0 cce_dtype=0 replica_group_size=8 port_peer_only=False  layer=timed_kernel
E   Current Instruction I-4026 : DVE TensorScalarPtr wait:S[Pool_88]>=37 out=[dt.bfloat16@gemma_x1_mine_197_set:[[1152, 128], [1, 288]]] in=[dt.float32@gemma_y2_1_3570_set:[[288, 128], [1, 288]], dt.float32@gemma_roots1_194_set+5:[[8, 128], [1, 1]], dt.bfloat16@gemma_x1_mine_197_set+288:[[1152, 128], [1, 288]]] op0=AluOpType.mult reverse0=False op1=AluOpType.add reverse1=False apply_transpose=False is_tensor_scalar_addr=False is_scalar_tensor_tensor=True is_tensor_tensor_scan=False negate_second_output=False  update:S[DVE_88]++1 layer=timed_kernel
E   Prior READ AP: PhysicalAccessPattern(ap=[[1152, 128], [1, 288]], offset=0, dtype=dt.bfloat16, dynamic_ap_info=None, memref='gemma_x1_mine_197', memsetref='gemma_x1_mine_197_set', shape_register=None, bass_ap=None)
E   Current WRITE AP: PhysicalAccessPattern(ap=[[1152, 128], [1, 288]], offset=0, dtype=dt.bfloat16, dynamic_ap_info=None, memref='gemma_x1_mine_197', memsetref='gemma_x1_mine_197_set', shape_register=None, bass_ap=None)
E   Shadow view of prior READ:720
E   Shadow view of current WRITE:720
E   Prior Instruction Traceback:
E     File "test_sim_stack_gemma_jetmoe_whisper_b.py", line 1161, in test_tile_stack_gemma_jetmoe_whisper_b
E       _rtest()
E     File "test_sim_stack_gemma_jetmoe_whisper_b.py", line 867, in test_tile_stack_gemma_jetmoe_whisper_b
E       _ret = tile_stack_gemma_jetmoe_whisper_b_kernel(tc, ins, outs)
E     File "src/main.py:17, in tile_stack_gemma_jetmoe_whisper_b_kernel
E       schedule__run_program(*layers)
E     File "src/schedule.py:122, in schedule__run_program
E       schedule__gemma_to_jetmoe(g, j)
E     File "src/schedule.py:47, in schedule__gemma_to_jetmoe
E       gemma_order_mlp__down_tile(g, 2)
E     File "src/gemma/order_mlp.py:76, in gemma_order_mlp__down_tile
E       gemma_down__output_columns(k, 0)
E     File "src/gemma/down.py:22, in gemma_down__output_columns
E       k.ex_out.everyone(k.out_all[t][:], own, **common_exchange__slots(1)).wait()
E     File "src/common/exchange.py:64, in everyone
E       count = self.cc.remote_dma_broadcast_einops(dst, src, remote_sem=slot, **how, **pattern)
E     File "concourse/tile.py", line 989, in remote_dma_broadcast_einops
E     File "concourse/bass.py", line 830, in remote_dma_broadcast_einops
E   Current Instruction Traceback:
E     File "test_sim_stack_gemma_jetmoe_whisper_b.py", line 1161, in test_tile_stack_gemma_jetmoe_whisper_b
E       _rtest()
E     File "test_sim_stack_gemma_jetmoe_whisper_b.py", line 867, in test_tile_stack_gemma_jetmoe_whisper_b
E       _ret = tile_stack_gemma_jetmoe_whisper_b_kernel(tc, ins, outs)
E     File "src/main.py:17, in tile_stack_gemma_jetmoe_whisper_b_kernel
E       schedule__run_program(*layers)
E     File "src/schedule.py:122, in schedule__run_program
E       schedule__gemma_to_jetmoe(g, j)
E     File "src/schedule.py:49, in schedule__gemma_to_jetmoe
...
E     File "src/common/matmul.py:24, in common_matmul__scaled_sum
E       return nc.vector.scalar_tensor_tensor(out=out, in0=in_, scalar=scalar, in1=addend, op0=common_types__ALU.mult, op1=common_types__ALU.add)
E   caused by RuntimeError: in instruction I-4026: OpDebugInfo(OpDebugInfoData { op_name: None, tensorizer_id: None, filename: Some("tile_stack_gemma_jetmoe_whisper_b.py"), lineno: Some(657), bass_funcname: Some("common_matmul__scaled_sum"), kernel_name: Some("test_tile_stack_gemma_jetmoe_whisper_b:timed_kernel"), 
E   (The other workers' errors are in this exception's `raised`, and on stderr.)
1 failed
~~~

## Why

In src/gemma/down.py, the changed output_columns writes its result into x1[:, t, :] and sends those bytes through ex_out, so each of the four tiles has its own slice of x1_mine. The changed kernel passed. When every tile wrote slice 0 instead, the race detector raised RaceCondition: the vector write for tile 1 had waited only for collective_27_88 >= 16, while the send of tile 0, which reads that slice, brings it to 32. This bears out the separate slices; the runs do not isolate the new weight layout, banks, step order, earlier placement of hid0 to hid2, or the addend overwritten in place.

In these runs, output sends from bytes of their own for each tile held, and a later tile's write into the bytes of an output send not yet waited for failed.

Read before the verdict: src/common/plan.py:1-75, src/common/plan.py:76-150, src/gemma/plan.py:1-78, src/common/exchange.py:1-80, src/gemma/order_mlp.py:1-80, src/gemma/order_attention.py:1-80, src/gemma/qkv.py:1-80, src/common/stream.py:1-80, src/common/exchange.py:80-135, lib/concourse/tile.py:727-806.
